# Will this change to a Trainium2 kernel pass its check?

The kernel runs 3 model parts in a row (swinl, vae, smol135) on the 8 cores of one Trainium2 chip. It is written with Tile and Bass and kept as a source tree under src/, which a build step joins into one file. The check builds it, runs it in the instruction-level simulator with the race detector on, and compares the outputs with a reference. The source before the change passes.

## The change

~~~diff
--- a/src/common/exchange.py
+++ b/src/common/exchange.py
@@ -22,17 +22,16 @@
                 cc.remote_dma(theirs[g][:], t[:, 1 - r % 2, :], remote_sem=cc.sems[g], **route(arm, r ^ 1))
         for g, t in enumerate(theirs):
             cc.wait_inc(cc.sems[g], 16, acquire=[t[:]])
-def scatter(m, xs, x, pieces, stats, every, mine):
+def scatter(m, xs, x, pieces, every, mine):
     with m.tc.collective(replica_groups=EIGHT, shared_outs=[xs[:], every[:]], sems=2, alternate_barrier_sems=True) as cc:
+        inc = cc.remote_dma_broadcast_einops(every[:], mine, remote_sem=cc.sems[1], repeat="R p f -> S p R f")
         for arm, r in arms(m):
             for peer, a, b, n, engines in pieces[r]:
                 cc.remote_dma(xs[:, b : b + n, :], x[:, a : a + n, :], remote_sem=cc.sems[0], **route(arm, peer, engines))
             if not pieces[r]:
                 cc.wait_entry_barrier(synchronizes=[xs[:]])
-        stats()
-        inc = cc.remote_dma_broadcast_einops(every[:], mine, remote_sem=cc.sems[1], repeat="R p f -> S p R f")
+        cc.wait_inc(cc.sems[1], inc, acquire=[every[:]])
         cc.wait_inc(cc.sems[0], 16, acquire=[xs[:]])
-        cc.wait_inc(cc.sems[1], inc, acquire=[every[:]])
 def collect(m, there, slot, mine):
     with m.tc.collective(replica_groups=EIGHT, shared_outs=[there[:]], sems=1, alternate_barrier_sems=True) as cc:
         for arm, r in arms(m):
--- a/src/common/pipes.py
+++ b/src/common/pipes.py
@@ -19,4 +19,7 @@
         i = m.nc.tensor.transpose(out=ps[:, 128 * n : 128 * n + 128], in_=block, identity=m.c.eye)
     i.then_inc(l.pe, 1)
     return ps[:, 0 : 128 * len(blocks)]
+def warm(m, bank, n, start=True):
+    for _ in range(n):
+        m.nc.tensor.matmul(m.bank[bank][:, 256:512], lhsT=m.c.eye, rhs=m.c.tab16[:], start=start, stop=True, skip_group_check=True)
 
--- a/src/schedule.py
+++ b/src/schedule.py
@@ -26,11 +26,11 @@
         swinl_front.run(m)
         exchange.swap(m, s.mixr, s.mix)
         swinl_back.run(m)
-        exchange.scatter(m, v.xs, s.xl, swinl_plan.pieces(), lambda: swinl_back.stats(m), v.st1, s.st1[:].rearrange("p k c s -> p (k c s)"))
+        exchange.scatter(m, v.xs, s.xl, swinl_plan.pieces(), v.st1, s.st1[:].rearrange("p k c s -> p (k c s)"))
         swinl_back.rows(m)
-        decode_prep.run(m)
         vae_blocks.first(m)
         exchange.gather(m, v.st2, v.st2l[:], "R p f -> S p R f")
+        decode_prep.run(m)
         vae_blocks.second(m)
         exchange.gather(m, v.st3, v.st3l[:], "R p f -> S p R f")
         vae_attn.normed(m)
--- a/src/swinl/back.py
+++ b/src/swinl/back.py
@@ -1,4 +1,4 @@
-from src.common import consts, stream
+from src.common import consts, pipes, stream
 from src.common.order import whole
 from src.swinl import ln2, mlp, oproj, out, plan
 from src.vae import plan as vae_plan
@@ -6,6 +6,7 @@
     s, l = m.s, m.lanes[1]
     done = {}
     with m.tc.tile_critical(name="swinl_back", done=done):
+        pipes.warm(m, 4, 24)
         consts.columns(m, l, 1, 7)
         m.nc.vector.wait_ge(l.pe, 1)
         consts.evacuate(m, l, 1, 7)
@@ -18,15 +19,12 @@
         mlp.run(m, l, pe=7, act=7, dve=15)
         m.nc.scalar.preload_act_table_set("sqrt_and_others")
         out.residual_out(m, l, pe=31, act=31, dve=23)
+        out.stats(m, l, act=32, dve=26)
         done |= stream.finished(m.rings[1], loads)
         done[l.act, 32] = whole([s.xl])
         done[l.act, 34] = whole([m.c.vec[1], m.c.eps, s.mv2, s.h2, s.rs2, s.nb2, s.h2t, s.hid, s.xr, *m.bank])
-        done[l.dve, 26] = whole([m.c.vec[1], *s.mix, s.mixo, s.st2, s.mv2, s.rs2, s.nb2, s.h2, s.h2t, s.x1, s.xl, *m.bank])
+        done[l.dve, 27] = whole([m.c.vec[1], *s.mix, s.mixo, s.st2, s.mv2, s.rs2, s.nb2, s.h2, s.h2t, s.x1, s.xl, s.st1, *m.bank])
         done[l.pe, 33] = whole([m.c.rows[1], m.c.tab16, m.c.ones, s.xo, s.bo, s.mixo, *s.mixr, s.wo, s.h2, s.h2t, *s.wup, *s.wdn, s.hid, s.x1, *m.bank])
-def stats(m):
-    s, l = m.s, m.lanes[2]
-    with m.tc.tile_critical(name="swinl_stats", done={(l.dve, 1): whole([s.xl, s.st1])}):
-        out.stats(m, l)
 def rows(m):
     s, l = m.s, m.lanes[0]
     with m.tc.tile_critical(name="swinl_rows", done={(l.pe, 2): whole([s.xl, s.xr, m.c.tab16, *m.bank[:2]]), (l.dve, 1): whole([s.yo, m.bank[0]]), (l.act, 1): whole([s.yo, m.bank[1]])}):
--- a/src/swinl/out.py
+++ b/src/swinl/out.py
@@ -11,10 +11,13 @@
         else:
             S.wait_ge(l.pe, pe + 2)
             S.activation(out=out, in_=ps, func=IDENT, bias=b).then_inc(l.act, 1)
-def stats(m, l):
+def stats(m, l, act, dve):
+    V = m.nc.vector
+    V.wait_ge(l.act, act)
+    V.wait_ge(l.dve, dve)
     for k in range(4):
         for c, (a, b) in enumerate(((0, 128), (128, 160))):
-            i = m.nc.vector.bn_stats(out=m.s.st1[:, k, c, :], in_=m.s.xl[:, a:b, k])
+            i = V.bn_stats(out=m.s.st1[:, k, c, :], in_=m.s.xl[:, a:b, k])
     i.then_inc(l.dve, 1)
 def rows(m, l):
     s, V, S, P = m.s, m.nc.vector, m.nc.scalar, m.nc.tensor
--- a/src/vae/blocks.py
+++ b/src/vae/blocks.py
@@ -62,6 +62,7 @@
         V.tensor_tensor(out=v.mv[:, :, 1], in0=v.mv[:, :, 1], in1=v.d[:], op=ALU.add).then_inc(l.dve, 1)
         norms.group_scale(m, l, 4, v.mv[:].rearrange("p k c -> p (k c)"), m.c.group, "vae_g_r1", "vae_b_r1", pe=4, act=2, dve=6)
         S.preload_act_table_set("silu_and_others")
+        pipes.warm(m, 5, 16)
         activate(m, l, v.s1, lambda k: v.xs[:, :, k], 2, act=3, dve=13)
         pipes.conv(m, l, FIRST, v.wc1, v.s1, WIDE - 2, dve=14)
         S.preload_act_table_set("sqrt_and_others")
@@ -70,9 +71,9 @@
             i = V.bn_stats(out=v.st2l[:, 6 * k : 6 * k + 6], in_=m.bank[FIRST[k]][:, 1 : 1 + N])
         i.then_inc(l.dve, 1)
         done |= stream.finished(m.rings[0], rows + loads)
-        done[l.act, 7] = whole([v.wkt, v.s1, v.sd, v.sc, v.sh, v.d, v.xs, m.c.eps, *m.bank[:5]])
-        done[l.dve, 18] = whole([v.st2l, v.wkt, v.tmp, v.st1, v.mv, v.d, v.sd, v.sc, v.sh, v.s1, m.c.vec[1], m.c.edge, *m.bank[:5]])
-        done[l.pe, 9] = whole([v.wk, v.ct, v.wc1, v.mv, v.s1, m.c.tab16, m.c.tab32, m.c.ones, *m.bank[:5]])
+        done[l.act, 7] = whole([v.wkt, v.s1, v.sd, v.sc, v.sh, v.d, v.xs, m.c.eps, *m.bank[:6]])
+        done[l.dve, 18] = whole([v.st2l, v.wkt, v.tmp, v.st1, v.mv, v.d, v.sd, v.sc, v.sh, v.s1, m.c.vec[1], m.c.edge, *m.bank[:6]])
+        done[l.pe, 9] = whole([v.wk, v.ct, v.wc1, v.mv, v.s1, m.c.tab16, m.c.tab32, m.c.ones, *m.bank[:6]])
 def second(m):
     v, l, V, S, P = m.v, m.lanes[0], m.nc.vector, m.nc.scalar, m.nc.tensor
     done = {}
@@ -90,6 +91,7 @@
                 average(m, l, v.st2, dve=0)
                 norms.group_scale(m, l, 4, v.mv[:].rearrange("p k c -> p (k c)"), m.c.group16, "vae_g_r2", "vae_b_r2", pe=0, act=0, dve=3)
         S.preload_act_table_set("silu_and_others")
+        pipes.warm(m, 5, 16, start=False)
         activate(m, l, v.s2, lambda k: m.bank[FIRST[k]][:, 0 : WIDE - 2], 1, act=1, dve=10)
         pipes.conv(m, l, SECOND, v.wc2, v.s2, N, dve=11)
         S.preload_act_table_set("sqrt_and_others")
~~~

## Review

The diff adds warm in src/common/pipes.py, which writes columns 256 to 512 of a bank, and calls it in src/vae/blocks.py for bank 5, once with start=False. This look at src/vae/blocks.py asks which banks FIRST and SECOND name, and what the banks hold around the new call in the first block.

~~~text
$ cat -n src/vae/blocks.py | sed -n '1,80p'
1	from src.common import norms, pipes, stream
2	from src.common.api import ALU, COPY, IDENT, SILU, XY
3	from src.common.order import whole
4	from src.smol135 import keys
5	from src.smol135 import plan as decode_plan
6	from src.vae import plan
7	from src.vae.config import HALO, N, TILES, WIDE
8	FIRST, SECOND = (0, 1, 2, 3), (5, 6, 7, 4)
9	def average(m, l, every, dve):
10	    v, V = m.v, m.nc.vector
11	    part = lambda c: every[:].rearrange("p r (k c) -> p (r k) c", c=6).rearrange("p n (h c) -> p n h c", c=3)[:, :, :, c]
12	    m2 = v.m2[:].rearrange("p (n h) -> p n h", h=2)
13	    V.tensor_tensor(out=m2, in0=part(1), in1=part(1), op=ALU.mult).then_inc(l.dve, 1)
14	    V.wait_ge(l.dve, dve + 1)
15	    V.scalar_tensor_tensor(out=part(2), in0=part(2), scalar=2.0 / N, in1=m2, op0=ALU.mult, op1=ALU.add).then_inc(l.dve, 1)
16	    V.wait_ge(l.dve, dve + 2)
17	    pairs = every[:].rearrange("p r (k h c) -> p k c r h", k=TILES, c=3)[:, :, 1:3]
18	    V.tensor_reduce(out=v.mv[:], in_=pairs, axis=XY, op=ALU.add).then_inc(l.dve, 1)
19	def activate(m, l, t, src, n, act, dve):
20	    v, V, S, w = m.v, m.nc.vector, m.nc.scalar, t.shape[2]
21	    S.wait_ge(l.dve, dve)
22	    for k in range(TILES):
23	        S.activation(out=t[:, k, :], in_=src(k), func=SILU, scale=v.sc[:, k : k + 1], bias=v.sh[:, k : k + 1]).then_inc(l.act, 1)
24	        V.wait_ge(l.act, act + k + 1)
25	        for a, side in ((0, 0), (w - n, 1)):
26	            i = V.tensor_scalar(out=t[:, k, a : a + n], in0=t[:, k, a : a + n], scalar1=m.c.edge[:, side : side + 1], scalar2=None, op0=ALU.mult)
27	        i.then_inc(l.dve, 1)
28	def fold_keys(m, l):
29	    v, V, S = m.v, m.nc.vector, m.nc.scalar
30	    for e in range(4):
31	        ps = pipes.flips(m, l, e, [v.wk[:, c, 128 * e : 128 * e + 128] for c in range(4)])
32	        if e % 2 == 0:
33	            V.wait_ge(l.pe, e + 1)
34	            V.tensor_copy(v.wkt[:, e, :], ps).then_inc(l.dve, 1)
35	        else:
36	            S.wait_ge(l.pe, e + 1)
37	            S.activation(out=v.wkt[:, e, :], in_=ps, func=COPY).then_inc(l.act, 1)
38	def first(m):
39	    v, l, V, S, P = m.v, m.lanes[1], m.nc.vector, m.nc.scalar, m.nc.tensor
40	    done = {}
41	    with m.tc.tile_critical(name="vae_first", done=done):
42	        rows = plan.biases(m)
43	        stream.send(m, m.rings[0], rows)
44	        loads = decode_plan.cache(m, "k", 0) + decode_plan.cache(m, "k", 1)
45	        m.nc.sync.wait_ge(l.dve, 4)
46	        stream.send(m, m.rings[0], loads, len(rows))
47	        fold_keys(m, l)
48	        P.wait_ge(l.dve, 2)
49	        P.wait_ge(l.act, 2)
50	        stream.landed(P, m.rings[0], 0, 1)
51	        for o in range(TILES):
52	            P.matmul(m.bank[FIRST[o]][:, 0 : WIDE - 2], lhsT=v.ct[0:2, 128 * o : 128 * o + 128], rhs=m.c.ones[0:2, 0 : WIDE - 2], start=True, stop=False)
53	        V.tensor_copy(v.tmp[:, :, 0:48].rearrange("p k (r s) -> p k r s", r=4), v.st1[:, 0:4, :].rearrange("p r (k s) -> p k r s", k=4))
54	        V.tensor_copy(v.tmp[:, :, 48:54], v.st1[:, 4, :].rearrange("p (k s) -> p k s", k=4)[:, :, 0:6]).then_inc(l.dve, 1)
55	        V.wait_ge(l.dve, 3)
56	        for k in range(TILES):
57	            i = V.bn_aggr(out=v.mv[:, k, :], in_=v.tmp[:, k, :])
58	        i.then_inc(l.dve, 1)
59	        V.wait_ge(l.dve, 4)
60	        V.tensor_tensor(out=v.d[:], in0=v.mv[:, :, 0], in1=v.mv[:, :, 0], op=ALU.mult).then_inc(l.dve, 1)
61	        V.wait_ge(l.dve, 5)
62	        V.tensor_tensor(out=v.mv[:, :, 1], in0=v.mv[:, :, 1], in1=v.d[:], op=ALU.add).then_inc(l.dve, 1)
63	        norms.group_scale(m, l, 4, v.mv[:].rearrange("p k c -> p (k c)"), m.c.group, "vae_g_r1", "vae_b_r1", pe=4, act=2, dve=6)
64	        S.preload_act_table_set("silu_and_others")
65	        activate(m, l, v.s1, lambda k: v.xs[:, :, k], 2, act=3, dve=13)
66	        pipes.conv(m, l, FIRST, v.wc1, v.s1, WIDE - 2, dve=14)
67	        S.preload_act_table_set("sqrt_and_others")
68	        for k in range(TILES):
69	            V.wait_ge(l.pe, 6 + k)
70	            i = V.bn_stats(out=v.st2l[:, 6 * k : 6 * k + 6], in_=m.bank[FIRST[k]][:, 1 : 1 + N])
71	        i.then_inc(l.dve, 1)
72	        done |= stream.finished(m.rings[0], rows + loads)
73	        done[l.act, 7] = whole([v.wkt, v.s1, v.sd, v.sc, v.sh, v.d, v.xs, m.c.eps, *m.bank[:5]])
74	        done[l.dve, 18] = whole([v.st2l, v.wkt, v.tmp, v.st1, v.mv, v.d, v.sd, v.sc, v.sh, v.s1, m.c.vec[1], m.c.edge, *m.bank[:5]])
75	        done[l.pe, 9] = whole([v.wk, v.ct, v.wc1, v.mv, v.s1, m.c.tab16, m.c.tab32, m.c.ones, *m.bank[:5]])
76	def second(m):
77	    v, l, V, S, P = m.v, m.lanes[0], m.nc.vector, m.nc.scalar, m.nc.tensor
78	    done = {}
79	    with m.tc.tile_critical(name="vae_second", done=done):
80	        loads = decode_plan.cache(m, "v", 0) + decode_plan.cache(m, "v", 1)
~~~

FIRST is banks 0 to 3 and SECOND is 5, 6, 7, 4 (line 8), so the warm call of the first block hits a bank outside FIRST, while that of the second hits SECOND[0]. Following the start=False hunk, this look asks what already accumulates in bank 5 in the second block and in which columns.

~~~text
$ cat -n src/vae/blocks.py | sed -n '76,125p'
76	def second(m):
77	    v, l, V, S, P = m.v, m.lanes[0], m.nc.vector, m.nc.scalar, m.nc.tensor
78	    done = {}
79	    with m.tc.tile_critical(name="vae_second", done=done):
80	        loads = decode_plan.cache(m, "v", 0) + decode_plan.cache(m, "v", 1)
81	        m.nc.sync.wait_ge(l.dve, 1)
82	        stream.send(m, m.rings[1], loads)
83	        for o in range(TILES):
84	            ps = m.bank[SECOND[o]][:, 0:N]
85	            if o == 3:
86	                P.wait_ge(l.dve, 6)
87	            P.matmul(ps, lhsT=v.b2[0:1, 128 * o : 128 * o + 128], rhs=m.c.ones[0:1, 0:N], start=True, stop=False)
88	            P.matmul(ps, lhsT=m.c.eye, rhs=v.xs[:, HALO : HALO + N, o], start=False, stop=False)
89	            if o == 2:
90	                average(m, l, v.st2, dve=0)
91	                norms.group_scale(m, l, 4, v.mv[:].rearrange("p k c -> p (k c)"), m.c.group16, "vae_g_r2", "vae_b_r2", pe=0, act=0, dve=3)
92	        S.preload_act_table_set("silu_and_others")
93	        activate(m, l, v.s2, lambda k: m.bank[FIRST[k]][:, 0 : WIDE - 2], 1, act=1, dve=10)
94	        pipes.conv(m, l, SECOND, v.wc2, v.s2, N, dve=11)
95	        S.preload_act_table_set("sqrt_and_others")
96	        for k in range(TILES):
97	            V.wait_ge(l.pe, 2 + k)
98	            V.bn_stats(out=v.st3l[:, 6 * k : 6 * k + 6], in_=m.bank[SECOND[k]][:, 0:N]).then_inc(l.dve, 1)
99	            S.wait_ge(l.dve, 15 + k)
100	            S.activation(out=v.xin[:, k, :], in_=m.bank[SECOND[k]][:, 0:N], func=IDENT).then_inc(l.act, 1)
101	        P.wait_ge(l.act, 5)
102	        for j, banks in ((0, (0, 1)), (1, (2, 3)), (2, (5, 6))):
103	            if j == 2:
104	                P.wait_ge(l.act, 7)
105	            keys.flip(m, l, j, banks, pe=5 + 2 * j, act=9 + j, dve=18 + j)
106	        done |= stream.finished(m.rings[1], loads)
107	        done[l.act, 12] = whole([v.xin, v.s2, v.sd, v.sc, v.sh, v.d, m.c.eps, m.d.kt, *m.bank])
108	        done[l.dve, 18] = whole([v.st3l])
109	        done[l.dve, 21] = whole([v.st2, v.m2, v.mv, v.d, v.sd, v.sc, v.sh, v.s2, m.d.kt, m.c.vec[1], m.c.edge, *m.bank])
110	        done[l.pe, 11] = whole([v.b2, v.xs, v.wc2, v.mv, v.s2, m.d.kn, m.c.tab16, m.c.tab32, m.c.ones, *m.bank])
~~~

What accumulates in bank 5 also depends on the convolution. The diff edits src/common/pipes.py, so this look asks which start flag, columns and waits conv and flips use there.

~~~text
$ cat -n src/common/pipes.py | sed -n '1,30p'
1	from src.common.api import BF16
2	def dense(m, l, banks, w, src, n):
3	    for o in range(4):
4	        for k in range(4):
5	            i = m.nc.tensor.matmul(m.bank[banks[o]][:, 0:n], lhsT=w[:, k, 128 * o : 128 * o + 128], rhs=src[:, k, :], start=k == 0, stop=k == 3)
6	        i.then_inc(l.pe, 1)
7	def conv(m, l, banks, w, src, n, dve):
8	    P = m.nc.tensor
9	    for k in range(4):
10	        P.wait_ge(l.dve, dve + k)
11	        for o in range(4):
12	            for j in range(3):
13	                i = P.matmul(m.bank[banks[o]][:, 0:n], lhsT=w[:, j, k, 128 * o : 128 * o + 128], rhs=src[:, k, j : j + n], start=False, stop=k == 3 and j == 2)
14	            if k == 3:
15	                i.then_inc(l.pe, 1)
16	def flips(m, l, bank, blocks):
17	    ps = m.bank[bank][:].bitcast(BF16)
18	    for n, block in enumerate(blocks):
19	        i = m.nc.tensor.transpose(out=ps[:, 128 * n : 128 * n + 128], in_=block, identity=m.c.eye)
20	    i.then_inc(l.pe, 1)
21	    return ps[:, 0 : 128 * len(blocks)]
~~~

Both convolutions write columns 0 to n with start=False (src/common/pipes.py line 13): the first block's in banks 0 to 3, opened at line 52 of src/vae/blocks.py, the second's in the banks opened at line 87, bank 5 among them. This look asks for the values of N and WIDE, where eye and tab16 are made, and how bank is allocated.

~~~text
$ grep -rnE '^N\b|WIDE\b.*=|HALO\b.*=|eye\b|tab16\b|bank ?=|\bbank\(|def whole|skip_group' src
src/swinl/ln2.py:29:            i = P.transpose(out=spot(f)[:, 80 * k : 80 * k + 80], in_=s.h2[:80, k, 128 * f : 128 * f + 128], identity=m.c.eye[:80, :80])
src/swinl/mlp.py:23:        i = P.matmul(out, lhsT=s.wdn[u // 6][:, u % 6, 128 * f : 128 * f + 128], rhs=s.hid[:, u, :], start=u == 0 and f % 3 == 0, stop=u == HIDDEN - 1, skip_group_check=True)
src/swinl/mlp.py:32:                P.matmul(out, lhsT=s.x1[:80, part, k, 128 * f : 128 * f + 128], rhs=m.c.eye[:80, :80], start=False, stop=False, skip_group_check=True)
src/swinl/front.py:37:        nc.vector.tensor_copy(c.tab16[:, 128:256], c.tab32[:, 128:256]).then_inc(l.dve, 1)
src/swinl/front.py:49:        done[l.pe, pe] = whole([c.tab16, c.ones, s.h, s.ht, s.wq, s.wk, s.wv, *s.bias, s.qz, s.kt, s.v, s.p, s.pt, c.rows[0], *m.bank])
src/swinl/front.py:50:        done[l.dve, dve] = done.get((l.dve, dve), []) + whole([c.tab16, c.tab32, c.ones, c.ones32, c.eps, c.vec[0], s.bo, c.rows1, s.x, s.h, s.st, s.mv, s.rs, s.ht, s.qt, s.v, s.bv, s.mx, s.pt, s.rec, *m.bank])
src/swinl/attn.py:44:        i = P.transpose(out=ps[:, col : col + 128], in_=s.p[:, UNITS * (p % 3) + tile, 128 * k : 128 * k + 128], identity=m.c.eye)
src/swinl/attn.py:68:                P.matmul(out[:, 0:256], lhsT=lhs, rhs=pt[:, j, 256 * k : 256 * k + 256], start=k == 0, stop=k == 2, skip_group_check=True)
src/swinl/attn.py:69:                last = P.matmul(out[:, 256:320], lhsT=lhs, rhs=pt[:, k // 2, c : c + 64], start=False, stop=k == 2, skip_group_check=True)
src/swinl/back.py:25:        done[l.pe, 33] = whole([m.c.rows[1], m.c.tab16, m.c.ones, s.xo, s.bo, s.mixo, *s.mixr, s.wo, s.h2, s.h2t, *s.wup, *s.wdn, s.hid, s.x1, *m.bank])
src/swinl/back.py:32:    with m.tc.tile_critical(name="swinl_rows", done={(l.pe, 2): whole([s.xl, s.xr, m.c.tab16, *m.bank[:2]]), (l.dve, 1): whole([s.yo, m.bank[0]]), (l.act, 1): whole([s.yo, m.bank[1]])}):
src/swinl/qkv.py:14:    bank = m.bank[PROJECT_BANK[name]]
src/swinl/qkv.py:27:    bank = m.bank[PROJECT_BANK[name.upper()]]
src/swinl/out.py:25:            i = P.transpose(out=ps[:80, 128 * f : 128 * f + 128], in_=src, identity=m.c.eye)
src/swinl/ln1.py:24:    V.tensor_copy(m.c.tab16[:, 0:128], m.c.tab32[:, 0:128]).then_inc(l.dve, 1)
src/swinl/ln1.py:37:            i = P.transpose(out=ps[:, 128 * t : 128 * t + p], in_=s.h[:p, t, 128 * f : 128 * f + 128], identity=m.c.eye[:p, :p])
src/swinl/oproj.py:10:        P.matmul(ps, lhsT=m.c.eye[:80, :80], rhs=s.xo[:80, k, cols], start=True, stop=False)
src/vae/config.py:1:N, HALO, WIDE = 96, 2, 100
src/vae/attn.py:65:        done[l.pe, 15] = whole([v.wq, v.wkt, v.h, v.qt, v.bk, m.d.kn, m.c.tab16, *m.bank])
src/vae/attn.py:111:            i = P.transpose(out=ps[:, 96 * t : 96 * t + 96], in_=v.p[:N, 128 * t : 128 * t + 128], identity=m.c.eye[:N, :N])
src/vae/attn.py:147:        done[l.pe, 18] = whole([v.row, v.one, v.q2, v.ht, v.p, v.hn, v.pt, v.ph, v.wv, v.mix, v.wo, m.c.tab16, *m.bank])
src/vae/attn.py:150:    with m.tc.tile_critical(name="vae_rows", done={(l.pe, 1): whole([v.yt, m.c.tab16, m.bank[3]]), (l.dve, 1): whole([v.yo, m.bank[3]])}):
src/vae/attn.py:153:            i = P.transpose(out=ps[:, 128 * k : 128 * k + 128], in_=v.yt[:, k, :], identity=m.c.eye)
src/vae/blocks.py:52:            P.matmul(m.bank[FIRST[o]][:, 0 : WIDE - 2], lhsT=v.ct[0:2, 128 * o : 128 * o + 128], rhs=m.c.ones[0:2, 0 : WIDE - 2], start=True, stop=False)
src/vae/blocks.py:66:        pipes.conv(m, l, FIRST, v.wc1, v.s1, WIDE - 2, dve=14)
src/vae/blocks.py:75:        done[l.pe, 9] = whole([v.wk, v.ct, v.wc1, v.mv, v.s1, m.c.tab16, m.c.tab32, m.c.ones, *m.bank[:5]])
src/vae/blocks.py:88:            P.matmul(ps, lhsT=m.c.eye, rhs=v.xs[:, HALO : HALO + N, o], start=False, stop=False)
src/vae/blocks.py:93:        activate(m, l, v.s2, lambda k: m.bank[FIRST[k]][:, 0 : WIDE - 2], 1, act=1, dve=10)
src/vae/blocks.py:110:        done[l.pe, 11] = whole([v.b2, v.xs, v.wc2, v.mv, v.s2, m.d.kn, m.c.tab16, m.c.tab32, m.c.ones, *m.bank])
src/common/arena.py:6:    ("c_tab32", F, 512), ("c_tab16", B, 256), ("c_ones", B, 128), ("c_ones32", F, 128), ("c_eps", F, 2),
src/common/arena.py:65:    m.bank = [nc.alloc_psum_tensor(f"bank{b}", [128, 512], F32) for b in range(8)]
src/common/order.py:5:def whole(tensors):
src/common/consts.py:14:    eye = np.eye(128, dtype=np.float32)
src/common/consts.py:15:    group = np.kron(np.eye(8, dtype=np.float32), np.full((16, 16), 1.0 / 16, np.float32))
src/common/consts.py:16:    m.tables = nc.inline_tensor(np.concatenate([eye, eye[::-1], group, group / 16], axis=1), name="tables")
src/common/consts.py:20:    half = np.repeat(np.eye(2, dtype=np.float32), 64, axis=0)
src/common/consts.py:27:    c.eye, c.flip, c.eye32, c.group = c.tab16[:, 0:128], c.tab16[:, 128:256], c.tab32[:, 0:128], c.tab32[:, 256:384]
src/common/consts.py:67:    m.nc.tensor.transpose(out=m.bank[bank][:, 0:64].bitcast(BF16)[:, 0:n], in_=m.c.rows[k][:n, :], identity=m.c.eye[:n, :n]).then_inc(l.pe, 1)
src/common/pipes.py:19:        i = m.nc.tensor.transpose(out=ps[:, 128 * n : 128 * n + 128], in_=block, identity=m.c.eye)
src/smol135/mlp.py:5:N = 16
(45 lines in all)
~~~

The warm matmul of the second block has start=False on columns 256 to 512 of bank 5. This look asks where the pages describe the effect of start on a PSUM bank and what skip_group_check switches off.

~~~text
$ grep -rnE 'skip_group_check|accumulation group|zero region|pending.zero|accumulate.*(flag|bit)|start=True|start=False|start_flag' docs
(library or docs, not printed)
~~~

N is 96 and WIDE 100 (src/vae/config.py line 1), so warm shares no columns with the groups; the page on PSUM says that start=True clears the written bits of the whole bank on the 32-partition quadrants that the matmul writes, and that the simulator's group check goes by bank and quadrant. This look at that page, lines 154 to 173, asks whether a skipped matmul with stop set closes the open group.

~~~text
$ cat -n docs/trainium-docs/memories/02-psum.md | sed -n '154,173p'
(library or docs, not printed)
~~~

By that page (lines 154 to 173) the simulator's group check allows a single open group in each bank and quadrant, which stop=True closes; a matmul with skip_group_check=True is exempt from the check and opens no group. Whether its stop closes a group that is already open is still a question. This look asks where the library source decides it.

~~~text
$ grep -rnE 'skip_group_check|no group open|middle of an accumulation|pending_group|open_group|group_open' lib/concourse
(library or docs, not printed)
~~~

The search finds the skip flag in two stubs and in one kernel, and no line that decides the closing, so whether a skipped stop closes an open group stays open. The second block reads banks FIRST at line 93 and decode_prep now runs between the two blocks; this look asks which banks and tiles decode_prep uses.

~~~text
$ grep -rnE 'decode_prep|m\.bank|tile_critical|def |lanes\[|banks|from src' src/smol135
src/smol135/mlp.py:1:from src.common.api import ALU, BF16, SILU, X
src/smol135/mlp.py:2:from src.common.order import whole
src/smol135/mlp.py:3:from src.smol135 import rms
src/smol135/mlp.py:4:from src.smol135.config import FEATS
src/smol135/mlp.py:6:def by_core(t):
src/smol135/mlp.py:8:def share(m):
src/smol135/mlp.py:9:    d, l, V, S, P = m.d, m.lanes[0], m.nc.vector, m.nc.scalar, m.nc.tensor
src/smol135/mlp.py:11:    with m.tc.tile_critical(name="decode_mlp", done=done):
src/smol135/mlp.py:19:                    i = P.matmul(m.bank[1 + n][:96, N * j : N * j + N], lhsT=w[:, k, 96 * j : 96 * j + 96], rhs=h[:, :, k, :], start=k == 0, stop=k == FEATS - 1)
src/smol135/mlp.py:22:        S.activation(out=d.gs[:96, :], in_=m.bank[1][:96, 0 : 2 * N], func=SILU).then_inc(l.act, 1)
src/smol135/mlp.py:25:        V.tensor_tensor(out=d.hid[:96, :], in0=m.bank[2][:96, 0 : 2 * N], in1=d.gs[:96, :], op=ALU.mult).then_inc(l.dve, 1)
src/smol135/mlp.py:30:                i = P.matmul(m.bank[3][:n, N * f : N * f + N], lhsT=d.wd[:96, j, 128 * f : 128 * f + n], rhs=d.hid[:96, N * j : N * j + N], start=j == 0, stop=j == 1)
src/smol135/mlp.py:33:        V.tensor_copy(d.part[:, 0:64], m.bank[3][:, 0:64])
src/smol135/mlp.py:34:        V.tensor_copy(d.part[:64, 64:80], m.bank[3][:64, 64:80]).then_inc(l.dve, 1)
src/smol135/mlp.py:35:        done[l.act, 2] = whole([d.r, m.c.eps, d.gs, *m.bank[:2]])
src/smol135/mlp.py:36:        done[l.dve, 6] = whole([d.x1all, d.sq, d.t, d.r, d.h, m.c.vec[1], d.gs, d.hid, d.part, *m.bank[:4]])
src/smol135/mlp.py:37:        done[l.pe, 4] = whole([m.c.ones, d.sq, d.h, d.wg, d.wu, d.hid, d.wd, *m.bank[:4]])
src/smol135/mlp.py:38:def total(m):
src/smol135/mlp.py:39:    d, l, V, P = m.d, m.lanes[1], m.nc.vector, m.nc.tensor
src/smol135/mlp.py:41:    with m.tc.tile_critical(name="decode_total", done=done):
src/smol135/mlp.py:47:        ps = m.bank[0][0:N, 0:320].bitcast(BF16)
src/smol135/mlp.py:53:        done[l.dve, 3] = whole([d.parts, d.tot, d.x1all, d.y2, d.yo, m.bank[0]])
src/smol135/mlp.py:54:        done[l.pe, 1] = whole([d.y2, m.c.tab16, m.bank[0]])
src/smol135/attn.py:1:from src.common.api import ALU, COPY, EXP, X, XY, ds
src/smol135/attn.py:2:from src.common import stream
src/smol135/attn.py:3:from src.common.order import whole
src/smol135/attn.py:4:from src.smol135 import plan, rms
src/smol135/attn.py:5:from src.smol135.config import BLOCKS, FEATS, HEADS, PAIRS
src/smol135/attn.py:8:def tokens(m, l):
src/smol135/attn.py:14:def project(m, l, pe, act, dve):
src/smol135/attn.py:19:            i = P.matmul(m.bank[bank][0:2, 0 : b - a], lhsT=d.h[:, 2 * k : 2 * k + 2], rhs=d.w3[:, k, a:b], start=k == 0, stop=k == FEATS - 1)
src/smol135/attn.py:23:        S.activation(out=d.raw[:2, 64 + a : 64 + b], in_=m.bank[bank][0:2, 0 : b - a], func=COPY).then_inc(l.act, 1)
src/smol135/attn.py:31:    V.tensor_copy(d.vnew[:2, :, 0, :], m.bank[3][0:2, 0:192].rearrange("p (h i) -> p h i", i=64)).then_inc(l.dve, 1)
src/smol135/attn.py:32:def rope(m, l, pe, act, dve):
src/smol135/attn.py:38:            i = P.matmul(m.bank[bank][:, 2 * n : 2 * n + 2], lhsT=src[0:2, 64 * n : 64 * n + 128], rhs=m.c.eye[0:2, 0:2], start=True, stop=True)
src/smol135/attn.py:45:            src = m.bank[4 + step][rows, 2 * at : 2 * at + 2 * heads].rearrange("p (h b) -> p b h", b=2)
src/smol135/attn.py:54:def scores(m, l, pe, dve):
src/smol135/attn.py:59:        i = P.matmul(m.bank[7][0:2, COLS * j : COLS * j + COLS], lhsT=d.kr[:, j % 3, :], rhs=q(j), start=True, stop=True)
src/smol135/attn.py:64:            i = P.matmul(m.bank[6][:, at : at + COLS], lhsT=d.kt[:, j, t, :], rhs=q(j), start=True, stop=True)
src/smol135/attn.py:67:    V.tensor_tensor(out=d.sc[0:2, BLOCKS, :], in0=m.bank[7][0:2, 0:36], in1=m.c.newmask[0:2, :], op=ALU.add).then_inc(l.dve, 1)
(80 lines in all)
~~~

The output was cut at 40 of 80 lines and did not show decode_prep. The diff moves decode_prep.run within src/schedule.py, so this look asks which module that name imports and what stands before and after the two blocks.

~~~text
$ cat -n src/schedule.py | sed -n '1,50p'
1	from contextlib import ExitStack
2	from concourse import mybir
3	from src.common import arena, consts, exchange, order, stream
4	from src.common.api import BF16, ds
5	from src.smol135 import attn as decode_attn
6	from src.smol135 import mlp as decode_mlp
7	from src.smol135 import prep as decode_prep
8	from src.swinl import back as swinl_back
9	from src.swinl import front as swinl_front
10	from src.swinl import plan as swinl_plan
11	from src.vae import attn as vae_attn
12	from src.vae import blocks as vae_blocks
13	class Machine:
14	    pass
15	def run(tc, ins, outs):
16	    with ExitStack() as stack:
17	        m = Machine()
18	        m.tc, m.nc, m.ins, m.outs = tc, tc.nc, ins, outs
19	        arena.draw(m, stack)
20	        m.lanes = [order.lanes(m, n) for n in "abc"]
21	        m.rings = stream.rings(m)
22	        consts.place(m)
23	        nc, s, v = m.nc, m.s, m.v
24	        m.y0, m.y1 = nc.dram_tensor("y0_all", [1280, 768], BF16), nc.dram_tensor("y1_all", [768, 512], BF16)
25	        nc.gpsimd.memset(v.xs[:], 0.0)
26	        swinl_front.run(m)
27	        exchange.swap(m, s.mixr, s.mix)
28	        swinl_back.run(m)
29	        exchange.scatter(m, v.xs, s.xl, swinl_plan.pieces(), lambda: swinl_back.stats(m), v.st1, s.st1[:].rearrange("p k c s -> p (k c s)"))
30	        swinl_back.rows(m)
31	        decode_prep.run(m)
32	        vae_blocks.first(m)
33	        exchange.gather(m, v.st2, v.st2l[:], "R p f -> S p R f")
34	        vae_blocks.second(m)
35	        exchange.gather(m, v.st3, v.st3l[:], "R p f -> S p R f")
36	        vae_attn.normed(m)
37	        exchange.gather(m, v.ht[:].rearrange("p k (r t) -> p k r t", r=8), v.h[:], "R p k t -> S p k R t")
38	        vae_attn.queries(m)
39	        vae_attn.attend(m)
40	        exchange.gather(m, m.d.every, v.tail[:], "R p f -> S p R f")
41	        vae_attn.rows(m)
42	        exchange.collect(m, m.y0, lambda r: m.y0[160 * r : 160 * r + 160, :].rearrange("(s p) d -> p s d", p=80), s.yo[:80])
43	        exchange.collect(m, m.y1, lambda r: m.y1[96 * r : 96 * r + 96, :], v.yo[:96, :])
44	        store(m, 0, m.y0, s.yo[:80], lambda t: t[0:160, :].rearrange("(s p) d -> p s d", p=80), 160)
45	        store(m, 1, m.y1, v.yo[:96, :], lambda t: t[0:96, :], 96)
46	        decode_attn.run(m)
47	        exchange.gather(m, m.d.x1all, m.d.x1[:].rearrange("p f b -> p (f b)"), "R p f -> S p R f")
48	        decode_mlp.share(m)
49	        exchange.gather(m, m.d.parts, m.d.part[:], "R p f -> S p R f")
50	        decode_mlp.total(m)
~~~

decode_prep is src/smol135/prep.py, and before the change it ran between swinl_back.rows and vae_blocks.first (lines 30 to 32). This look asks which banks, tiles, lane and rings it uses, now that it comes after the gather of v.st2.

~~~text
$ cat -n src/smol135/prep.py | sed -n '1,70p'
1	from src.common.api import ALU
2	from src.common.consts import column
3	from src.common.order import whole
4	def run(m):
5	    d, l, V, G = m.d, m.lanes[2], m.nc.vector, m.nc.gpsimd
6	    tails = (d.w3, d.wg, d.wu)
7	    fills = [(d.sc, d.sc[:, 11, :], -1e30), (d.vnew, d.vnew[:], 0.0), (d.kr, d.kr[:], 0.0), (d.qr, d.qr[:], 0.0), (d.raw, d.raw[:], 0.0), (d.swap, d.swap[:], 0.0), (d.x, d.x[:], 0.0), (d.x1, d.x1[:], 0.0), (d.part, d.part[:], 0.0)]
8	    with m.tc.tile_critical(name="decode_prep", done={(l.pool, 1): whole([t for t, _, _ in fills]), (l.dve, 1): whole([d.rt, m.c.vec[1], m.c.sel, *tails])}):
9	        for _, view, value in fills:
10	            i = G.memset(view, value)
11	        i.then_inc(l.pool, 1)
12	        for t in tails:
13	            V.memset(t[64:128, 4, :], 0.0)
14	        for k, name in enumerate(("smol135_cos", "smol135_sin")):
15	            i = V.tensor_scalar(out=d.rt[:, k, :, :].rearrange("p s h -> p (s h)"), in0=m.c.sel[:, 4 * k : 4 * k + 4], scalar1=column(m, name), scalar2=None, op0=ALU.mult)
16	        i.then_inc(l.dve, 1)
~~~

The lanes are three semaphore sets, and dropping swinl_stats changes which blocks follow each other on one lane. This look at src/common/order.py asks whether the counts are reset there.

~~~text
$ cat -n src/common/order.py | sed -n '1,60p'
1	from collections import namedtuple
2	Lanes = namedtuple("Lanes", "pe act dve pool")
3	def lanes(m, name):
4	    return Lanes(*(m.tc.alloc_semaphore(f"{name}_{e}") for e in Lanes._fields))
5	def whole(tensors):
6	    return [t[:] for t in tensors]
~~~

The tiles are placed in src/common/arena.py, and decode_prep may now write where tiles of the first and second blocks lie. This look asks for the offsets and the overlaps there.

~~~text
$ cat -n src/common/arena.py | sed -n '1,75p'
1	from types import SimpleNamespace
2	from src.common.api import BF16, F32, U8
3	SBUF_BYTES = 207 * 1024
4	B, F = BF16, F32
5	CONST = [
6	    ("c_tab32", F, 512), ("c_tab16", B, 256), ("c_ones", B, 128), ("c_ones32", F, 128), ("c_eps", F, 2),
7	    ("c_rows0", B, 128), ("c_vec0", F, 18), ("c_rows1", B, 128), ("c_vec1", F, 94), ("c_edge", F, 2), ("c_sel", F, 8), ("c_newmask", F, 36),
8	    ("v_xs", B, 100, 4), ("v_st1", F, 8, 48),
9	]
10	ATT = [
11	    ("s_x", B, 3, 768), ("s_h", B, 3, 768), ("s_ht", B, 6, 320), ("s_wq", B, 6, 384), ("s_wk", B, 6, 384), ("s_wv", B, 6, 384),
12	    ("s_bias0", B, 4, 576), ("s_bias1", B, 4, 576), ("s_bias2", B, 4, 576), ("s_bv", B, 384),
13	    ("s_qt", B, 3, 320), ("s_qz", B, 3, 4, 320), ("s_kt", B, 3, 320), ("s_v", B, 3, 384), ("s_p", B, 15, 384), ("s_mx", F, 32),
14	    ("s_pt", B, 4, 2, 1024), ("s_ln", F, 320), ("s_rec", F, 2, 320), ("s_st", F, 3, 2, 6), ("s_mv", F, 3, 2), ("s_rs", F, 6),
15	]
16	ATT_NEXT = [
17	    ("v_wc1", B, 3, 4, 512), ("v_wk", B, 4, 512), ("v_wkt", B, 4, 512), ("v_wc2", B, 3, 4, 512), ("v_wq", B, 4, 512), ("v_wv", B, 4, 512), ("v_wo", B, 4, 512),
18	    ("d_kn", B, 6, 11, 128), ("d_vn", B, 6, 11, 128),
19	]
20	BACK = [
21	    ("s_mix0", B, 2, 160), ("s_mix1", B, 2, 160), ("s_mix2", B, 2, 160), ("s_mixr0", B, 160), ("s_mixr1", B, 160), ("s_mixr2", B, 160),
22	    ("s_xl", B, 160, 4), ("s_xr", B, 160, 2), ("s_st1", F, 4, 2, 6), ("s_yo", B, 2, 768),
23	    ("s_st2", F, 2, 2, 6), ("s_mv2", F, 2, 2), ("s_rs2", F, 4), ("s_nb2", F, 2),
24	]
25	BACK_LOW = [
26	    ("s_mixo", B, 3, 160), ("s_wo", B, 6, 768), ("s_xo", B, 2, 768), ("s_bo", B, 768), ("s_h2", B, 2, 768), ("s_h2t", B, 6, 160), ("s_x1", B, 2, 2, 768), ("s_hid", B, 24, 160),
27	]
28	BACK_NEXT = [
29	    ("d_raw", B, 896), ("d_swap", B, 896), ("d_vnew", B, 3, 2, 64), ("d_sc", F, 12, 36), ("d_e", B, 12, 36), ("d_qa", F, 3, 18), ("d_qr", B, 2, 9, 2), ("d_kr", B, 3, 2),
30	    ("d_nx", F, 18), ("d_mx", F, 18), ("d_m18", F, 1), ("d_dg", F, 18), ("d_mb", F, 18), ("d_es", F, 18), ("d_rec", F, 18), ("d_rs2", F, 18, 2), ("d_un", F, 18, 2), ("d_mix", B, 2, 9),
31	    ("d_x", F, 5, 2), ("d_sq", B, 80), ("d_r", F, 32), ("d_t", F, 80), ("d_h", B, 80), ("d_every", B, 8, 64), ("d_x1", F, 5, 2), ("d_x1all", F, 8, 10),
32	    ("d_hid", B, 32), ("d_gs", F, 32), ("d_part", F, 80), ("d_parts", F, 8, 80), ("d_tot", F, 80), ("d_y2", B, 80), ("d_yo", B, 640), ("d_rt", F, 2, 2, 2),
33	]
34	MLPW = [(f"s_w{n}{c}", B, 6, 768) for c in range(4) for n in ("up", "dn")]
35	MLPW_NEXT = [
36	    ("d_kt", B, 6, 11, 128), ("d_wo", B, 9, 576), ("d_w3", B, 5, 960), ("d_wg", B, 5, 192), ("d_wu", B, 5, 192), ("d_wd", B, 2, 576),
37	    ("v_tmp", F, 4, 54), ("v_mv", F, 4, 2), ("v_m2", F, 64), ("v_d", F, 4), ("v_sd", F, 4), ("v_sc", F, 4), ("v_sh", F, 4), ("v_ct", B, 512), ("v_b2", B, 512), ("v_xin", F, 4, 96), ("v_s1", B, 4, 100), ("v_s2", B, 4, 98),
38	    ("v_st2l", F, 24), ("v_st2", F, 8, 24), ("v_st3l", F, 24), ("v_st3", F, 8, 24), ("v_h", B, 4, 96), ("v_ht", B, 4, 768), ("v_qt", B, 4, 96), ("v_q2", B, 4, 96),
39	    ("v_row", B, 96), ("v_bk", B, 4), ("v_hn", B, 6, 512), ("v_p", B, 768), ("v_mx", F, 4), ("v_sm", F, 4), ("v_one", B, 384), ("v_pt", B, 6, 96), ("v_ph", B, 4, 96),
40	    ("v_mix", B, 4, 96), ("v_yt", B, 4, 96), ("v_tail", B, 64), ("v_yo", B, 512),
41	]
42	STRETCHES = ((CONST,), (ATT, ATT_NEXT), (BACK + BACK_LOW,), (MLPW, MLPW_NEXT))
43	def size(entry):
44	    n = 4 if entry[1] == F32 else 2
45	    for d in entry[2:]:
46	        n *= d
47	    return -(-n // 32) * 32
48	def draw(m, stack):
49	    nc = m.nc
50	    stack.enter_context(nc.sbuf_tensor("arena", [128, SBUF_BYTES], U8))
51	    base = nc.sbuf_base - SBUF_BYTES
52	    for owner in "csvd":
53	        setattr(m, owner, SimpleNamespace())
54	    def lay(entries, at):
55	        for e in entries:
56	            t = nc.alloc_sbuf_tensor_at(e[0], [128, *e[2:]], e[1], offset=base + at)
57	            setattr(getattr(m, e[0][0]), e[0][2:], t)
58	            at += size(e)
59	        return at
60	    top = 0
61	    for uses in STRETCHES:
62	        low = top + sum(map(size, BACK)) if uses[0][0] is BACK[0] else None
63	        top = max([lay(u, top) for u in uses] + ([lay(BACK_NEXT, low)] if low else []))
64	        assert top <= SBUF_BYTES, (uses[0][0][0], top)
65	    m.bank = [nc.alloc_psum_tensor(f"bank{b}", [128, 512], F32) for b in range(8)]
66	    s = m.s
67	    s.bias, s.mix, s.mixr = ([getattr(s, f"{n}{g}") for g in range(3)] for n in ("bias", "mix", "mixr"))
68	    s.wup, s.wdn = ([getattr(s, f"w{n}{c}") for c in range(4)] for n in ("up", "dn"))
~~~

decode_prep names no bank and uses lane 2 while the first and second blocks use lanes 1 and 0; src/common/order.py shows no reset of the counts, and src/common/arena.py gives d_ and v_ tiles of one list separate offsets. Open: the library's entry barrier, the closing effect of a skipped stop, lane reuse, and residual_out's increments. The question is how the check comes out.

## Verdict

1. The change adds warm matmuls on banks 4 and 5, moves the statistics into swinl_back, sends them before the xs pieces, and moves decode_prep after the gather of v.st2.
2. Heaviest risk, bank 5 in the second block: blocks.py lines 87 and 88 leave partial sums in columns 0 to 96. A warm start=True would clear their written bits; warm uses start=False on columns 256 to 512, so the sums stay and conv (pipes.py line 13) adds to them. A skipped matmul is exempt from the group check; that its stop does not close the group is likely, not read.
3. Bank 5 in the first block: FIRST is 0 to 3 (line 8), the bank is added to the done lists, and line 87 restarts it later on the same engine. Bank 4 in swinl_back is covered by the done lists with m.bank.
4. decode_prep (prep.py lines 8 to 16) names no bank, so conv results in banks 0 to 3 survive until line 93. Its tiles lie apart from the v_ tiles in arena.py.
5. Statistics: the old block likely waited through the done entries act 32 and dve 26; the new code waits for those counts directly, and done moves to 27. The increments in residual_out were not read: open, likely right.
6. Scatter: both waits still follow all sends. The entry barrier after an earlier broadcast, and lane reuse, were not read: open, likely harmless.

Forecast: passes.

## The check

~~~text
tile_stack_swinl_vae_smol135.py: 32 modules, 1424 lines
Relative error of output 0 in the simulator: 3.998e-03
Relative error of output 1 in the simulator: 4.599e-03
Relative error of output 2 in the simulator: 5.428e-03
1 passed
~~~

## What the pass rests on

The check passed, with relative errors of 3.998e-03, 4.599e-03 and 5.428e-03. The open points on the entry barrier and the lanes did not fail, which does not show why. This try asks whether the start=False on the warm call of the second block, in src/vae/blocks.py, carries the safety of bank 5.

In vae_second, lines 87 and 88 of the source before the change leave the bias plus the skip input as a partial sum in columns 0 to 96 of bank 5. The warm matmuls write columns 256 to 512 of that bank with start=False, which keeps its written bits. With start=True the bits of the whole bank are cleared, so the first conv matmul on bank 5 overwrites the partial sum instead of adding to it, and the first 128 channels lose bias and skip input. The skipped group check raises nothing, so the comparison should fail.

~~~diff
--- a/src/vae/blocks.py
+++ b/src/vae/blocks.py
@@ -91,7 +91,7 @@
                 average(m, l, v.st2, dve=0)
                 norms.group_scale(m, l, 4, v.mv[:].rearrange("p k c -> p (k c)"), m.c.group16, "vae_g_r2", "vae_b_r2", pe=0, act=0, dve=3)
         S.preload_act_table_set("silu_and_others")
-        pipes.warm(m, 5, 16, start=False)
+        pipes.warm(m, 5, 16, start=True)
         activate(m, l, v.s2, lambda k: m.bank[FIRST[k]][:, 0 : WIDE - 2], 1, act=1, dve=10)
         pipes.conv(m, l, SECOND, v.wc2, v.s2, N, dve=11)
         S.preload_act_table_set("sqrt_and_others")
~~~

Wrong values are likely: build and race detector should stay silent, output 1, likely the VAE result, should have a far larger relative error than 4.599e-03, while outputs 0 and 2 should keep theirs.

~~~text
tile_stack_swinl_vae_smol135.py: 32 modules, 1424 lines
Relative error of output 0 in the simulator: 3.998e-03
Relative error of output 1 in the simulator: 4.455e-01
Relative error of output 2 in the simulator: 5.160e-01
E   AssertionError: relative error 4.454772e-01 > 2e-2 in output 1
E   assert 0.4454772271914925 < 0.02
1 failed
~~~

## Why

In vae_second (src/vae/blocks.py), lines 87 and 88 leave bias and skip input as a partial sum in columns 0 to 96 of bank 5. By docs/trainium-docs/memories/02-psum.md, start=True on TRN2 clears the written bits of the whole bank on the 32-partition quadrants written, and the next start=False matmul onto the cleared places overwrites. With start=True as the one edit to the passing version, output 1 rose from 4.599e-03 to 4.455e-01. The runs do not isolate the scatter order, the moved decode_prep or the statistics' waits.

The try's forecast slipped on output 2, which rose to 5.160e-01, likely through v.tail (src/schedule.py line 40).

Here the comparison passed with no start=True matmul on bank 5 between line 88 and conv's additions, and failed with them there, although on other columns.

Read before the verdict: src/vae/blocks.py:1-80, src/vae/blocks.py:76-125, src/common/pipes.py:1-30, docs/trainium-docs/memories/02-psum.md:154-173, src/schedule.py:1-50, src/smol135/prep.py:1-70, src/common/order.py:1-60, src/common/arena.py:1-75.
